# Will this change to a Trainium2 kernel pass its check?

The kernel runs 3 model parts in a row (siglip, confl, internlm) on the 8 cores of one Trainium2 chip. It is written with Tile and Bass and kept as a source tree under src/, which a build step joins into one file. The check builds it, runs it in the instruction-level simulator with the race detector on, and compares the outputs with a reference. The source before the change passes.

## The change

~~~diff
--- a/src/common/exchange.py
+++ b/src/common/exchange.py
@@ -5,4 +5,8 @@
     return nc.gpsimd.remote_dma_broadcast_einops(out, src, remote_sem=sem, local_sem=s.sent, rearrange="R (S i) u f -> S (R i) u f")
 def prepare(nc, s):
     nc.gpsimd.remote_sem_update_broadcast(s.hello, s.sent, release=[])
+def mark(nc, s, i, *waits):
+    for w in waits:
+        nc.gpsimd.wait_ge(*w)
+    nc.gpsimd.remote_sem_update_broadcast(getattr(s, f"diag{i}"), s.sent, release=[])
 
--- a/src/common/sems.py
+++ b/src/common/sems.py
@@ -6,7 +6,7 @@
 cv_act sent norm_in2 kt_pe kt_act il_pe il_dve il_act il_sq fold_dve il_fold
 fold_pe fold_w fold_k hand_pe y_dve""".split()
 HALVES = ["own_pe", "own_dve", "own_act", "res_in"]
-REMOTE = ["gat0", "gat1", "sct00", "sct01", "sct10", "sct11", "conv", "yout0", "yout1", "yout2", "last", "free", "hello"]
+REMOTE = ["gat0", "gat1", "sct00", "sct01", "sct10", "sct11", "conv", "yout0", "yout1", "yout2", "last", "free", "hello", "diag0", "diag1", "diag2", "diag3", "diag4"]
 class Sems:
     def __init__(self, tc):
         for n in LOCAL:
--- a/src/prologue.py
+++ b/src/prologue.py
@@ -42,6 +42,9 @@
     values = lambda *r: iplan.values(nc, a, stream, ins, *r)
     weights = lambda *r: iplan.weights(nc, a, stream, ins, range(*r))
     nc.sync.wait_ge(s.vec_pe, 4)
+    for i in range(5):
+        nc.sync.wait_ge(getattr(s, f"diag{i}"), 16)
+        nc.sync.nop()
     wait(s.gat[1], 2)
     cplan.norms(nc, a, s, rows)
     cplan.load(nc, a, stream, ins)
--- a/src/schedule.py
+++ b/src/schedule.py
@@ -178,7 +178,7 @@
         nc.scalar.wait_ge(s.yout2, 16 * 4)
         nc.scalar.wait_ge(s.il_dve, 13)
         nc.scalar.nop().then_inc(s.fin3, 1)
-        nc.gpsimd.wait_ge(s.sent, 16 * (1 + 24 + 14 + 16 + 4 + 4))
+        nc.gpsimd.wait_ge(s.sent, 16 * (1 + 5 + 24 + 14 + 16 + 4 + 4))
         nc.gpsimd.wait_ge(s.hello, 16)
         nc.gpsimd.wait_ge(s.last, 16 * 4)
         nc.gpsimd.nop().then_inc(s.fin2, 1)
--- a/src/siglip/attn.py
+++ b/src/siglip/attn.py
@@ -1,4 +1,4 @@
-from src.common import attention, mlp
+from src.common import attention, exchange, mlp
 from src.siglip import chain, plan
 from src.siglip.config import D, DH
 def run(nc, a, s, stream):
@@ -12,6 +12,11 @@
     attention.run(nc, a, s, 0, q, k, v, mix, lambda hd: a["qkvb"][0:DH, 4 + hd : 5 + hd], DH, 0, 5, {8: half0[0:3], 9: half0[3:6]})
     mlp.down(project(nc, a, s, stream, 1), {})
     chain.loaded(nc, s, stream)
+    exchange.mark(nc, s, 0, (s.dn_act, 8), (s.dn_dve, 4))
+    exchange.mark(nc, s, 1, (s.norm_in, 128))
+    exchange.mark(nc, s, 2, stream.at(plan.BO), stream.at(plan.BD))
+    exchange.mark(nc, s, 3, (s.own_pe[0], 2))
+    exchange.mark(nc, s, 4, (s.own_dve[0], 3))
     chain.collect(nc, a, s, 0)
 def project(nc, a, s, stream, h):
     lhs = lambda m, u: a["mixT"][:, m, h * 256 + u * 128 : h * 256 + u * 128 + 128]
~~~

## Review

The diff adds exchange.mark with five remote semaphore broadcasts placed in src/siglip/attn.py before chain.collect, and five waits on nc.sync in src/prologue.py. This look at src/prologue.py around the hunk asks which instructions stand ahead of and behind the new sync waits, and what loads the sync queue issues there.

~~~text
$ cat -n src/prologue.py | sed -n '1,70p'
1	from src.common import consts, exchange, vectors
2	from src.common.exchange import ARRIVE
3	from src.confl import plan as cplan
4	from src.internlm import plan as iplan
5	from src.siglip import entry, qkv
6	from src.siglip import plan as splan
7	def first(nc, a, s, stream, ins, vs, vc, vt):
8	    pid = nc.scalar.partition_id()
9	    entry.load(nc, a, s, ins, pid)
10	    splan.vectors(vs, ins)
11	    vectors.load(nc.sync, vs, a["rowS"], s.vec_in, slice(splan.FIRST))
12	    splan.load(nc, a, stream, ins)
13	    consts.make(nc, a, s)
14	    exchange.prepare(nc, s)
15	    cplan.vectors(vc, vt, ins)
16	    iplan.vectors(vc, vt, ins)
17	    cplan.vectors_pid(vc, ins, pid)
18	    vectors.load(nc.sync, vs, a["rowS"], s.vec_in1, slice(splan.FIRST, None))
19	    vectors.load(nc.sync, vt, a["rowT"], s.vec_in3)
20	    vectors.load(nc.sync, vc, a["rowC"], s.vec_in2, slice(-cplan.PIDS))
21	    vectors.load(nc.scalar, vc, a["rowC"], s.vec_in2, slice(-cplan.PIDS, None))
22	    nc.tensor.wait_ge(s.con_dve, 1)
23	    ps = a.f32(7, vs.w)
24	    vectors.columns(nc, a, vs, a["rowS"], ps, (s.vec_in, 16 * splan.FIRST), s.vec_pe, slice(0, 18))
25	    nc.vector.wait_ge(s.vec_pe, 1)
26	    nc.vector.tensor_copy(a["biasA"][:, :], ps[:, 0:9])
27	    nc.vector.tensor_copy(a["gainA"][:, :], ps[:, 9:18]).then_inc(s.col_dve, 1)
28	    return pid
29	def small(nc, a, s, stream, ins):
30	    for eng in (nc.scalar, nc.gpsimd):
31	        eng.wait_ge(s.gat[1], ARRIVE)
32	    splan.load_norm(nc, a, s, ins)
33	    splan.load_rows(nc, a, stream, ins)
34	    cplan.load_rows(nc, a, stream, ins)
35	def weights(nc, a, s, stream, ins):
36	    nc.sync.wait_ge(s.gat[1], ARRIVE)
37	    splan.load_rest(nc, a, s, stream, ins)
38	    cplan.load_first(nc, a, stream, ins)
39	def later(nc, a, s, stream, ins, rows):
40	    wait = lambda sem, n: nc.sync.wait_ge(sem, ARRIVE * n)
41	    keys = lambda *r: iplan.keys(nc, a, stream, ins, range(*r))
42	    values = lambda *r: iplan.values(nc, a, stream, ins, *r)
43	    weights = lambda *r: iplan.weights(nc, a, stream, ins, range(*r))
44	    nc.sync.wait_ge(s.vec_pe, 4)
45	    wait(s.gat[1], 2)
46	    cplan.norms(nc, a, s, rows)
47	    cplan.load(nc, a, stream, ins)
48	    wait(s.sct[0][1], 2)
49	    keys(0, 3)
50	    wait(s.sct[1][1], 2)
51	    keys(3, 5)
52	    wait(s.sct[0][1], 3)
53	    keys(5, 6)
54	    wait(s.gat[1], 4)
55	    cplan.load_last(nc, a, stream, ins, cplan.F2UP)
56	    values(0, 2)
57	    keys(6, 7)
58	    wait(s.gat[1], 5)
59	    weights(1, 3)
60	    keys(7, 8)
61	    wait(s.conv, 1)
62	    weights(1)
63	    wait(s.sct[1][1], 5)
64	    cplan.load_last(nc, a, stream, ins, cplan.F2DOWN)
65	    wait(s.sct[1][1], 6)
66	    iplan.last(nc, a, stream, ins)
67	    values(2, 3)
68	    values(3, 4)
69	    wait(s.gat[1], 7)
70	    values(4, 6)
~~~

The lines of src/prologue.py put the new waits in later() after vec_pe 4 and before gat[1] 2, cplan.norms and cplan.load; splan.load_rest and load_norm are issued earlier in weights and small. This look at src/schedule.py, a hunk of the diff, asks where attn.run is called and in which order the calls after it stand.

~~~text
$ cat -n src/schedule.py | sed -n '1,75p'
1	from concourse import mybir
2	from src import prologue
3	from src.common import mlp, outputs, own, plan, vectors
4	from src.common.arena import Arena
5	from src.common.exchange import ARRIVE
6	from src.common.sems import Sems
7	from src.common.stream import Stream
8	from src.common.warm import table, warm
9	from src.confl import attn, chain, conv, ff, tables
10	from src.confl import plan as cplan
11	from src.confl import qkv as cqkv
12	from src.internlm import keys, mix, scores, spread
13	from src.internlm import qkv as iqkv
14	from src.siglip import attn as sattn
15	from src.siglip import chain as schain
16	from src.siglip import ff as sff
17	from src.siglip import start
18	ACT = mybir.ActivationFunctionType
19	BF = mybir.dt.bfloat16
20	def blocks(nc, a, s, stream, ins, pid, vs, vc, full, norms):
21	    S, C = (lambda n: a["vecS"][:, vs.col[n] :]), (lambda n: a["vecC"][:, vc.col[n] :])
22	    C1 = lambda n: C(n)[:, 0:1]
23	    key = lambda c: keys.chunk(nc, a, s, stream, c, (4, 7))
24	    got = lambda h, k, factor, seeded=False: chain.collect(nc, a, s, h, k, factor, seeded)
25	    take = lambda h: chain.handover(nc, a, s, h, 1, 288)
26	    go = lambda h, k, n: chain.settle(nc, a, s, h, k, n)
27	    out = lambda h, k: own.launch(nc, a, s, h, k, 256)
28	    keep = lambda h, k: own.save(nc, a, s, h, k, 256)
29	    sattn.run(nc, a, s, stream)
30	    table(nc, a, ACT.Gelu_apprx_tanh, 0)
31	    cplan.norm_rows(nc, s, ins, norms)
32	    warm(nc, a, 5, 4)
33	    schain.settle(nc, a, s, 0)
34	    own.launch(nc, a, s, 0, 0, 288)
35	    schain.collect(nc, a, s, 1)
36	    warm(nc, a, 4, 4)
37	    schain.settle(nc, a, s, 1)
38	    own.launch(nc, a, s, 1, 0, 288)
39	    warm(nc, a, 7, 4)
40	    up_bias = a["vecS"][:, vs.col["b_up"] : vs.col["b_up"] + 4], S("b_up_t")
41	    sff.up(nc, a, s, stream, 0, up_bias, {})
42	    cplan.load_gated(nc, a, s, ins, pid)
43	    tables.loaded(nc, s, stream)
44	    tables.expand(nc, a, s, stream, a["taps"])
45	    cqkv.clear(nc, a, s)
46	    sff.down(nc, a, s, stream, 0, {})
47	    sff.up(nc, a, s, stream, 1, up_bias, {3: lambda: take(0), 4: lambda: go(0, 1, 0)})
48	    sff.down(nc, a, s, stream, 1, {1: lambda: out(0, 1)})
49	    table(nc, a, ACT.Silu, 1)
50	    tables.turn(nc, a, s)
51	    warm(nc, a, 3, 4)
52	    up1 = lambda h, hooks: ff.up(nc, a, s, stream, h, "f1", 10 + 4 * h, 3, C("b_f1up"), cplan.F1UP, hooks)
53	    down1 = lambda h, hooks: ff.down(nc, a, s, stream, h, "f1", 10 + 4 * h, (24 + 4 * h, 20 + 4 * h, 4), cplan.F1DOWN, hooks)
54	    up1(0, {2: lambda: take(1), 3: lambda: go(1, 1, 0)})
55	    down1(0, {0: lambda: out(1, 1)})
56	    nc.tensor.wait_ge(s.tab_dve, 3)
57	    key(0)
58	    nc.tensor.wait_ge(s.up_act, 14)
59	    up1(1, {2: lambda: got(0, 2, 0.5), 3: lambda: go(0, 2, 1)})
60	    down1(1, {})
61	    nc.gpsimd.wait_ge(s.sct[1][1], ARRIVE * 3)
62	    out(0, 2)
63	    own.seed(nc, a, s, 1, 2, 256)
64	    key(1)
65	    got(1, 2, 0.5, True)
66	    go(1, 2, 1)
67	    nc.tensor.wait_ge(s.kt_act, 4)
68	    cqkv.project(nc, a, s, stream, 0, 4, C1)
69	    out(1, 2)
70	    cqkv.rotate(nc, a, s, 0)
71	    warm(nc, a, 12, 5)
72	    cqkv.project(nc, a, s, stream, 1, 4, C1)
73	    table(nc, a, ACT.Exp, 2)
74	    cqkv.rotate(nc, a, s, 1)
75	    keep(1, 2)
~~~

The lines of src/schedule.py show sattn.run at line 29, then norm_rows, schain.settle(0) at 33 and own.launch(0, 0, 288) at 34; the calls of small, weights and later lie outside them. This look at src/siglip/attn.py, a hunk of the diff, asks what run calls just before chain.collect.

~~~text
$ cat -n src/siglip/attn.py | sed -n '1,40p'
1	from src.common import attention, mlp
2	from src.siglip import chain, plan
3	from src.siglip.config import D, DH
4	def run(nc, a, s, stream):
5	    q = lambda hd, t: a["qT"][:, hd, t * 128 : t * 128 + 128]
6	    k = lambda hd: a["kT"][:, hd, :]
7	    v = lambda c, hd: a["V"][:, c, hd * DH : hd * DH + DH]
8	    mix = lambda hd, h: a["mixT"][0:DH, hd, h * 256 : h * 256 + 256]
9	    for sem in (s.qk_dve, s.qk_act, s.v_act, s.v_dve):
10	        nc.tensor.wait_ge(sem, 2)
11	    half0 = project(nc, a, s, stream, 0)
12	    attention.run(nc, a, s, 0, q, k, v, mix, lambda hd: a["qkvb"][0:DH, 4 + hd : 5 + hd], DH, 0, 5, {8: half0[0:3], 9: half0[3:6]})
13	    mlp.down(project(nc, a, s, stream, 1), {})
14	    chain.loaded(nc, s, stream)
15	    chain.collect(nc, a, s, 0)
16	def project(nc, a, s, stream, h):
17	    lhs = lambda m, u: a["mixT"][:, m, h * 256 + u * 128 : h * 256 + u * 128 + 128]
18	    ready = [(s.at_x, 2 * h + 1), (s.at_x, 2 * h + 2)]
19	    return mlp.steps(nc, a, s, h, (6 * h, 4 * h, 2 * h), D, lhs, [128, 128], a["sw_o"], ready, stream.at(plan.WO), (1, 4), banks=(2, 3, 0, 1))
~~~

The diff makes gpsimd wait for own_pe[0] 2, own_dve[0] 3, dn_act 8, dn_dve 4 and norm_in 128 inside attn.run, ahead of own.launch at src/schedule.py line 34. This grep over src/ asks where these semaphores are incremented and where they are waited on.

~~~text
$ grep -rnE 'own_pe|own_dve|dn_act|dn_dve|norm_in\b' src
src/internlm/spread.py:13:    nc.tensor.wait_ge(s.own_dve[1], own_done)
src/common/mlp.py:36:        s.pieces[bank] = (s.dn_dve, copied(q + 1)[1]) if on_dve else (s.dn_act, copied(q + 1)[0])
src/common/mlp.py:45:        (eng.tensor_copy(out, ps) if on_dve else eng.copy(out, ps)).then_inc(s.dn_dve if on_dve else s.dn_act, 1)
src/common/mlp.py:55:    nc.gpsimd.wait_ge(s.dn_act, copies[0])
src/common/mlp.py:56:    nc.gpsimd.wait_ge(s.dn_dve, copies[1])
src/common/own.py:20:    t.wait_ge(s.own_dve[h], 2 * k + 2)
src/common/own.py:32:    i.then_inc(s.own_pe[h], 1)
src/common/own.py:36:    v.wait_ge(s.own_pe[h], 2 * k + 2)
src/common/own.py:49:    v.scalar_tensor_tensor(mv[:, 1:2], mv[:, 0:1], mv[:, 0:1], mv[:, 1:2], ALU.mult, ALU.add).then_inc(s.own_dve[h], 1)
src/common/own.py:51:    nc.tensor.wait_ge(s.own_dve[h], 2 * k + 3)
src/common/own.py:52:    nc.tensor.matmul(stat(a, h), a["gsum"][:, :], a["mv"][:, h, :], start=False, stop=True, skip_group_check=True).then_inc(s.own_pe[h], 1)
src/common/own.py:55:    v.wait_ge(s.own_pe[h], 2 * k + 3)
src/common/own.py:68:    v.transpose(a[f"hsend{h}"][:, 0:W].rearrange("p (c t) -> p c t", c=K), xn.rearrange("p (q c) -> p c q", c=K)).then_inc(s.own_dve[h], 1)
src/common/own.py:70:    nc.scalar.wait_ge(s.own_dve[h], 2 * k + 4)
src/common/own.py:73:    nc.gpsimd.wait_ge(s.own_dve[h], 2 * k + 4)
src/common/sems.py:1:LOCAL = """zero up_pe up_act dn_pe dn_act dn_dve at_s at_m at_e at_r at_p at_t
src/common/sems.py:5:rot_act tab_pe tab_dve norm_in row_in glu_pe glu_act glu_dve cv_pe cv_dve cv_tr
src/common/sems.py:8:HALVES = ["own_pe", "own_dve", "own_act", "res_in"]
src/confl/chain.py:13:    v.wait_ge(s.own_pe[h], 2 * k + 2)
src/siglip/chain.py:7:    nc.vector.wait_ge(s.norm_in, 128)
src/siglip/plan.py:24:        spread(nc.gpsimd, a["normS"][:, i, :], ins[f"siglip_{n}"], s.norm_in)
src/siglip/qkv.py:43:            t.wait_ge(s.own_dve[1], 2)
~~~

The grep found own_pe incremented at src/common/own.py lines 32 and 52 and own_dve at 49 and 68; norm_in 128 is awaited at src/siglip/chain.py line 7. Hazards: gpsimd blocking before own.launch or the handover, sync behind it, a lost or shared count, queue order. This look asks what must precede lines 32, 49 and 52 of own.py.

~~~text
$ cat -n src/common/own.py | sed -n '1,80p'
1	from concourse import mybir
2	from src.common import exchange
3	from src.common.exchange import ARRIVE
4	from src.common.rsqrt import rsqrt1
5	ALU = mybir.AluOpType
6	BANK = 5
7	BIAS = (0, 1, 4, 5, 6, 7)
8	DIRECT = ((3, 4), (2, 3, 4, 5))
9	HALVED = (2, 5)
10	def place(a, h, k, W):
11	    return a.f32(BANK + h, W) if k in DIRECT[h] else a["xown"][:, h, 0:W]
12	def ones(a, h, k):
13	    return (a["selh"], a["selgh"]) if k in DIRECT[h] and k in HALVED else (a["sel"], a["selg"])
14	def stat(a, h):
15	    return a.bank[BANK + h][:, 500:502]
16	def epsilon(nc, a, h, k, first):
17	    return nc.tensor.matmul(stat(a, h), a["ones1"][:, :], a["eps"][:, int(k > 0), :], start=first, stop=False, skip_group_check=True)
18	def seed(nc, a, s, h, k, W):
19	    t, ps, direct = nc.tensor, a.f32(BANK + h, W), k in DIRECT[h]
20	    t.wait_ge(s.own_dve[h], 2 * k + 2)
21	    t.wait_ge(s.own_act[h], sum(j < k for j in DIRECT[h]))
22	    if direct:
23	        t.matmul(ps, a["ident32"][:, :], a["xown"][:, h, 0:W], start=True, stop=False, skip_group_check=True)
24	    epsilon(nc, a, h, k, not direct)
25	    t.matmul(ps, ones(a, h, k)[1][:, :], a["brow"][:, BIAS[k], 0:W], start=False, stop=False, skip_group_check=True)
26	def total(nc, a, s, h, k, W):
27	    t, ps, recv, sel = nc.tensor, a.f32(BANK + h, W), a[f"recv{h}"], ones(a, h, k)[0]
28	    for u in range(2):
29	        t.wait_ge(s.sct[h][u], ARRIVE * (k + 1))
30	        for g in range(4):
31	            i = t.matmul(ps[32 * g : 32 * g + 32, :], sel[:, u, :], recv[:, u, g * W : g * W + W], start=False, stop=u == 1, skip_group_check=True)
32	    i.then_inc(s.own_pe[h], 1)
33	def add(nc, a, s, h, k, W, factor):
34	    v, x = nc.vector, a["xown"][:, h, 0:W]
35	    v.drain()
36	    v.wait_ge(s.own_pe[h], 2 * k + 2)
37	    if k not in DIRECT[h]:
38	        v.scalar_tensor_tensor(x, a.f32(BANK + h, W), factor, x, ALU.mult, ALU.add)
39	        v.drain()
40	def update(nc, a, s, h, k, W, factor=1.0):
41	    add(nc, a, s, h, k, W, factor)
42	    rows(nc, a, s, h, place(a, h, k, W))
43	def rows(nc, a, s, h, x):
44	    v, st, mv = nc.vector, a["st"][:, h, :], a["mv"][:, h, :]
45	    v.bn_stats(st, x)
46	    v.drain()
47	    v.bn_aggr(mv, st)
48	    v.drain()
49	    v.scalar_tensor_tensor(mv[:, 1:2], mv[:, 0:1], mv[:, 0:1], mv[:, 1:2], ALU.mult, ALU.add).then_inc(s.own_dve[h], 1)
50	def average(nc, a, s, h, k):
51	    nc.tensor.wait_ge(s.own_dve[h], 2 * k + 3)
52	    nc.tensor.matmul(stat(a, h), a["gsum"][:, :], a["mv"][:, h, :], start=False, stop=True, skip_group_check=True).then_inc(s.own_pe[h], 1)
53	def moments(nc, a, s, h, k):
54	    v, ps, tot = nc.vector, stat(a, h), a["tot"][:, h, :]
55	    v.wait_ge(s.own_pe[h], 2 * k + 3)
56	    v.tensor_scalar(tot[:, 2:3], ps[:, 0:1], ps[:, 0:1], ps[:, 1:2], ALU.mult, ALU.subtract)
57	    return ps[:, 0:1], rsqrt1(v, tot[:, 2:3], a["nw"][:, h, :])
58	def normalize(nc, a, s, h, k, W, gain, bias):
59	    v, xn, tmp = nc.vector, a[f"xn{h}"][:, 0:W], a[f"tmp{h}"][:, 0:W]
60	    mean, r = moments(nc, a, s, h, k)
61	    v.scalar_tensor_tensor(tmp, place(a, h, k, W), mean, gain, ALU.subtract, ALU.mult)
62	    v.drain()
63	    v.scalar_tensor_tensor(xn, tmp, r, bias, ALU.mult, ALU.add)
64	    turn(nc, a, s, h, W)
65	def turn(nc, a, s, h, W):
66	    v, xn, K = nc.vector, a[f"xn{h}"][:, 0:W], W // 32
67	    v.drain()
68	    v.transpose(a[f"hsend{h}"][:, 0:W].rearrange("p (c t) -> p c t", c=K), xn.rearrange("p (q c) -> p c q", c=K)).then_inc(s.own_dve[h], 1)
69	def save(nc, a, s, h, k, W):
70	    nc.scalar.wait_ge(s.own_dve[h], 2 * k + 4)
71	    nc.scalar.copy(a["xown"][:, h, 0:W], place(a, h, k, W)).then_inc(s.own_act[h], 1)
72	def launch(nc, a, s, h, k, W, hold=True):
73	    nc.gpsimd.wait_ge(s.own_dve[h], 2 * k + 4)
74	    exchange.gather(nc, s, a[f"hall{h}"][:, :, 0:W], a[f"hsend{h}"][:, 0:W], s.gat[h])
75	    if hold:
76	        nc.gpsimd.wait_ge(s.gat[h], ARRIVE * (k + 2))
~~~

Lines 26 to 32 of own.py: total increments own_pe after sct waits on the tensor engine; line 49, reached from update at line 42, increments own_dve after add; no gpsimd instruction stands in lines 26 to 49; launch names gpsimd at lines 73 and 76. This look at src/common/mlp.py, from the dn_act and dn_dve waits of the grep at lines 55 and 56, asks what gpsimd does there and in which order.

~~~text
$ cat -n src/common/mlp.py | sed -n '1,64p'
1	from concourse import mybir
2	from src.common import exchange, tokens
3	from src.common.exchange import ARRIVE
4	ACT = mybir.ActivationFunctionType
5	def up(nc, a, s, h, n, K, w, sizes, func, bias, arrived, loaded, hooks):
6	    t, hall, hid = nc.tensor, a[f"hall{h}"], a[f"hid{h}"]
7	    t.wait_ge(s.gat[h], ARRIVE * arrived)
8	    t.wait_ge(*loaded)
9	    for m, rows in enumerate(sizes):
10	        ps = a.f32((n + m) % 2, 256)
11	        free(nc, s, (n + m) % 2)
12	        if n + m > 1:
13	            t.wait_ge(s.up_act, n + m - 1)
14	        for c in range(K):
15	            i = t.matmul(ps[0:rows, :], w(c, m), tokens.half(hall, c), start=c == 0, stop=c == K - 1)
16	        i.then_inc(s.up_pe, 1)
17	        nc.scalar.wait_ge(s.up_pe, n + m + 1)
18	        nc.scalar.activation(hid[0:rows, m, :], ps[0:rows, :], func, bias=bias(m)[0:rows, 0:1]).then_inc(s.up_act, 1)
19	        hooks.get(m, lambda: None)()
20	def pieces(D):
21	    return [(u, lo, min(512, D - lo)) for u in range(2) for lo in range(0, D, 512)]
22	def free(nc, s, bank):
23	    if bank in s.pieces:
24	        nc.tensor.wait_ge(*s.pieces.pop(bank))
25	def steps(nc, a, s, h, n, D, lhs, sizes, w, ready, loaded, dve=(), later=None, banks=(2, 3)):
26	    t, part, count = nc.tensor, a[f"part{h}"], len(pieces(D)) // 2
27	    def copied(q):
28	        mine = sum(p in dve for p in range(q))
29	        return n[1] + q - mine, n[2] + mine
30	    def step(q, u, lo, cols):
31	        if q == 0:
32	            t.wait_ge(*loaded)
33	        bank = banks[(n[0] + q) % len(banks)]
34	        free(nc, s, bank)
35	        ps, on_dve = a.f32(bank, cols), q in dve
36	        s.pieces[bank] = (s.dn_dve, copied(q + 1)[1]) if on_dve else (s.dn_act, copied(q + 1)[0])
37	        for m, rows in enumerate(sizes):
38	            if q == 0 or (u == 1 and lo == 0):
39	                t.wait_ge(*ready[m] if q == 0 else ready[-1])
40	            i = t.matmul(ps, lhs(m, u), w[0:rows, m, lo : lo + cols], start=m == 0, stop=m == len(sizes) - 1)
41	        i.then_inc(s.dn_pe, 1)
42	        eng = nc.vector if on_dve else nc.scalar
43	        eng.wait_ge(s.dn_pe, n[0] + q + 1)
44	        out = part[:, u, lo : lo + cols]
45	        (eng.tensor_copy(out, ps) if on_dve else eng.copy(out, ps)).then_inc(s.dn_dve if on_dve else s.dn_act, 1)
46	        if q % count == count - 1:
47	            send = lambda: scatter(nc, a, s, h, u, D, copied(q + 1))
48	            send() if later is None else later.append(send)
49	    return [lambda q=q, p=p: step(q, *p) for q, p in enumerate(pieces(D))]
50	def down(todo, hooks):
51	    for q, step in enumerate(todo):
52	        step()
53	        hooks.get(q, lambda: None)()
54	def scatter(nc, a, s, h, u, D, copies):
55	    nc.gpsimd.wait_ge(s.dn_act, copies[0])
56	    nc.gpsimd.wait_ge(s.dn_dve, copies[1])
57	    exchange.scatter(nc, s, a[f"recv{h}"][:, u : u + 1, 0:D], a[f"part{h}"][:, u : u + 1, 0:D], s.sct[h][u])
~~~

Lines 55 to 57 of mlp.py show scatter waiting on dn_act and dn_dve on gpsimd before each send, so mark 0 repeats waits of that kind. The marks also wait for stream.at(plan.BO) and stream.at(plan.BD). This look at src/siglip/plan.py, which the grep pointed to, asks which queue loads BO and BD and norm_in, and after which waits.

~~~text
$ cat -n src/siglip/plan.py | sed -n '1,65p'
1	from src.common.vectors import spread
2	from src.siglip.config import DH
3	WQ, WK, WV, BO, BD, UP, DOWN, DOWN_T, WO = range(9)
4	FIRST = 2
5	def vectors(vec, ins):
6	    g = lambda n: ins[f"siglip_{n}"]
7	    for n in ("b_a", "g_a"):
8	        vec.add(n, g(n), 9)
9	    for n in ("b_q", "b_k", "b_v"):
10	        vec.add(n, g(n), 1, 2)
11	    vec.add("b_up", g("b_up")[0:512], 4)
12	    vec.add("b_up_t", g("b_up")[512:538])
13	def rows(w, k):
14	    return w.rearrange("(p c) n -> p c n", c=k)
15	def load(nc, a, stream, ins):
16	    g = lambda n: ins[f"siglip_{n}"]
17	    for i, n in enumerate(("w_q", "w_k", "w_v")):
18	        stream.load(nc.scalar, WQ + i, a["sw_qkv"][:, i, :, :], rows(g(n), 9))
19	def load_rows(nc, a, stream, ins):
20	    for i, n in ((BO, "b_o"), (BD, "b_down")):
21	        stream.load(nc.scalar, i, a["brow"][:, i - BO, :], ins[f"siglip_{n}"].rearrange("(g w) -> g w", g=4))
22	def load_norm(nc, a, s, ins):
23	    for i, n in enumerate(("g_m", "b_m")):
24	        spread(nc.gpsimd, a["normS"][:, i, :], ins[f"siglip_{n}"], s.norm_in)
25	def load_rest(nc, a, s, stream, ins):
26	    g = lambda n: ins[f"siglip_{n}"]
27	    put = lambda i, out, in_: stream.load(nc.sync, i, out, in_)
28	    nc.sync.wait_ge(s.zero, 1)
29	    put(WO, a["sw_o"][0:DH, :, :], g("w_o").rearrange("(h p) n -> p h n", p=DH))
30	    put(UP, a["sw_up"][:, :, :], rows(g("w_up"), 9))
31	    put(DOWN, a["sw_down"][:, 0:4, :], rows(g("w_down")[0:512, :], 4))
32	    put(DOWN_T, a["sw_down"][0:26, 4, :], g("w_down")[512:538, :])
~~~

The lines of src/siglip/plan.py show BO and BD on nc.scalar (line 21), norm_in on nc.gpsimd (line 24) and WO on nc.sync after zero (line 29). Marks 3 and 4 wait for own_pe[0] 2 and own_dve[0] 3. This look at src/siglip/chain.py asks which calls raise those counts, and on which engines, after the marks.

~~~text
$ cat -n src/siglip/chain.py | sed -n '1,40p'
1	from src.common import own
2	from src.siglip import plan
3	from src.siglip.config import W
4	def loaded(nc, s, stream):
5	    for load in (plan.BO, plan.BD):
6	        nc.tensor.wait_ge(*stream.at(load))
7	    nc.vector.wait_ge(s.norm_in, 128)
8	def collect(nc, a, s, h):
9	    own.seed(nc, a, s, h, 0, W)
10	    own.total(nc, a, s, h, 0, W)
11	    own.update(nc, a, s, h, 0, W)
12	def settle(nc, a, s, h):
13	    own.average(nc, a, s, h, 0)
14	    own.normalize(nc, a, s, h, 0, W, a["normS"][:, 0, :], a["normS"][:, 1, :])
~~~

Lines 5 to 14 of src/siglip/chain.py name no gpsimd instruction; collect reaches tensor and vector code in own.py. Open: intermediate waits on sent, the arrival count behind hello and diag, the semaphore supply, and where small runs. This grep over src/ asks who waits on sent, hello and remote names, and where small, weights and later are called.

~~~text
$ grep -rnE '\bsent\b|hello|REMOTE|LOCAL|HALVES|ARRIVE =|alloc_sem|prologue\.|prepare\(|remote_|trigger|setattr|blocks\(|cleanup|sem_clear' src
src/prologue.py:14:    exchange.prepare(nc, s)
src/schedule.py:20:def blocks(nc, a, s, stream, ins, pid, vs, vc, full, norms):
src/schedule.py:166:        pid = prologue.first(nc, a, s, stream, ins, vs, vc, vt)
src/schedule.py:167:        start.run(nc, a, s, stream, a["vecS"][:, vs.col["b_q"] :], lambda: prologue.columns(nc, a, s, vs, vt, vc),
src/schedule.py:168:                  lambda: prologue.small(nc, a, s, stream, ins))
src/schedule.py:169:        prologue.weights(nc, a, s, stream, ins)
src/schedule.py:170:        prologue.later(nc, a, s, stream, ins, norms[:, :])
src/schedule.py:171:        blocks(nc, a, s, stream, ins, pid, vs, vc, full, norms[:, :])
src/schedule.py:181:        nc.gpsimd.wait_ge(s.sent, 16 * (1 + 24 + 14 + 16 + 4 + 4))
src/schedule.py:182:        nc.gpsimd.wait_ge(s.hello, 16)
src/internlm/mix.py:50:        outputs.send_blocks(nc, s, a["y2all"][:, 2 * g : 2 * g + 2, :], y2[rows, :], s.last)
src/common/outputs.py:6:        nc.gpsimd.remote_dma_broadcast_einops(out, part, remote_sem=sem, local_sem=s.sent, repeat="R u i w -> S R u i w")
src/common/outputs.py:7:def send_blocks(nc, s, every, src, sem):
src/common/outputs.py:9:    nc.gpsimd.remote_dma_broadcast_einops(every, part, remote_sem=sem, local_sem=s.sent, repeat="R q i w -> S (R i) q w")
src/common/stream.py:4:        self.ring, self.place = [tc.alloc_semaphore(f"load{i}") for i in range(RING)], {}
src/common/exchange.py:1:ARRIVE = 16
src/common/exchange.py:3:    return nc.gpsimd.remote_dma_broadcast_einops(out, src, remote_sem=sem, local_sem=s.sent, repeat="R p f -> S p R f")
src/common/exchange.py:5:    return nc.gpsimd.remote_dma_broadcast_einops(out, src, remote_sem=sem, local_sem=s.sent, rearrange="R (S i) u f -> S (R i) u f")
src/common/exchange.py:6:def prepare(nc, s):
src/common/exchange.py:7:    nc.gpsimd.remote_sem_update_broadcast(s.hello, s.sent, release=[])
src/common/sems.py:1:LOCAL = """zero up_pe up_act dn_pe dn_act dn_dve at_s at_m at_e at_r at_p at_t
src/common/sems.py:6:cv_act sent norm_in2 kt_pe kt_act il_pe il_dve il_act il_sq fold_dve il_fold
src/common/sems.py:8:HALVES = ["own_pe", "own_dve", "own_act", "res_in"]
src/common/sems.py:9:REMOTE = ["gat0", "gat1", "sct00", "sct01", "sct10", "sct11", "conv", "yout0", "yout1", "yout2", "last", "free", "hello"]
src/common/sems.py:12:        for n in LOCAL:
src/common/sems.py:13:            setattr(self, n, tc.alloc_semaphore(n))
src/common/sems.py:14:        for n in HALVES:
src/common/sems.py:15:            setattr(self, n, [tc.alloc_semaphore(f"{n}{h}") for h in range(2)])
src/common/sems.py:16:        for n in REMOTE:
src/common/sems.py:17:            setattr(self, n, tc.alloc_semaphore(n, fresh=True))
~~~

The grep shows small inside start.run at src/schedule.py lines 167 and 168, before blocks at 171, and sent awaited at line 181 alone among its matches. BO and BD come through stream semaphores kept in a ring (src/common/stream.py line 4). This grep of lib asks where semaphore supply, fresh allocation and remote_sem_update_broadcast are defined.

~~~text
$ grep -rnE 'fresh|def remote_sem_update_broadcast|NUM_SEM|num_sem|MAX_SEM|max_sem|semaphores? (available|left|exhaust)|out of sem|free_sem' lib/concourse
(library or docs, not printed)
~~~

That grep pointed to lib/concourse/tile_rust.pyi lines 734 to 749, on alloc_semaphore with its fresh argument and on fresh_semaphores_left; the number of ids was not shown. Mark 2 waits on stream.at for BO and BD. This look at src/common/stream.py asks whether a ring semaphore can be raised by later loads and what at returns.

~~~text
$ cat -n src/common/stream.py | sed -n '1,40p'
1	RING = 16
2	class Stream:
3	    def __init__(self, tc):
4	        self.ring, self.place = [tc.alloc_semaphore(f"load{i}") for i in range(RING)], {}
5	    def at(self, key):
6	        i = self.place[key]
7	        return self.ring[i % RING], 16 * (i // RING + 1)
8	    def load(self, eng, key, out, in_):
9	        assert key not in self.place, key
10	        i = self.place[key] = len(self.place)
11	        if i >= RING:
12	            eng.wait_ge(self.ring[i % RING], 16 * (i // RING))
13	        eng.dma_start(out=out, in_=in_).then_inc(self.ring[i % RING], 16)
~~~

Lines 8 to 13 of stream.py show a reused ring semaphore rising only after the earlier load has landed, so the BO and BD counts stay valid. Open: how far one broadcast raises a diag semaphore on each core, and limits on back-to-back broadcasts. This grep of docs asks what is said of the remote semaphore update.

~~~text
$ grep -rnE 'remote_sem_update|remote_sem|local_sem|release=|remote_dma_broadcast|fresh' docs
(library or docs, not printed)
~~~

That look settled neither how far one remote semaphore broadcast raises a count nor whether several in a row are limited. Those points and the semaphore supply stay open. The question for the run is whether the changed kernel passes.

## Verdict

1. The change adds seven gpsimd waits and five broadcasts before chain.collect, and five diag waits on sync in later().
2. Gpsimd block: mark 0 waits like scatter (mlp.py 55-56). norm_in, BO and BD are loaded on gpsimd and scalar (siglip/plan.py 21, 24) in small, handed to start.run (schedule.py 167-168) ahead of blocks (171). own_pe[0] 2 and own_dve[0] 3 come from tensor and vector (own.py 32, 49) once sct has arrived; the sends of half 0 stand before the marks on gpsimd (mlp.py 46-48, attn.py 11-13). No cycle appears there.
3. Sync block: the load_rest loads, WO among them, are issued before later() (schedule.py 169-170). The next wait, gat[1] 2, needs own.launch(1, 0) (schedule.py 38), which follows the marks on gpsimd. The diag waits therefore hold sync behind nothing later than that.
4. Counts: own_pe and own_dve only rise by ordered steps in own.py; a reused ring slot waits for the earlier load (stream.py 11-13). In the grep sent is awaited only at schedule.py 181, raised by 16 * 5.
5. Memory: no tile is moved, read or written by the marks.
6. Open: the arrival value of a diag broadcast and the fresh semaphore supply. Both follow hello's form (exchange.py 7, wait 16 at schedule.py 182) and are likely sound. The weightiest risk, deadlock, should not fire.

Forecast: passes.

## The check

~~~text
tile_stack_siglip_confl_internlm.py: 41 modules, 1538 lines
Relative error of output 0 in the simulator: 3.650e-03
Relative error of output 1 in the simulator: 4.978e-03
Relative error of output 2 in the simulator: 6.475e-03
1 passed
~~~

## What the pass rests on

The run passed with relative errors of 3.650e-03, 4.978e-03 and 6.475e-03, so the open arrival count and semaphore supply did not fail. Safety likely rests most on the sync order: load_rest issues WO before the diag waits. The question is whether the kernel deadlocks when those waits stand ahead of that load.

In the passing kernel sync issues splan.load_rest, with WO at src/siglip/plan.py line 29, before it waits for diag0 to diag4. The tensor engine waits for WO in mlp.steps, and its matmuls lead to dn_act and dn_dve, which mark 0 awaits on gpsimd. With the loop moved into weights ahead of load_rest, sync waits for marks that need WO, and WO waits behind sync. The kernel should stop in a cycle of waits on each core.

~~~diff
--- a/src/prologue.py
+++ b/src/prologue.py
@@ -34,6 +34,9 @@
     cplan.load_rows(nc, a, stream, ins)
 def weights(nc, a, s, stream, ins):
     nc.sync.wait_ge(s.gat[1], ARRIVE)
+    for i in range(5):
+        nc.sync.wait_ge(getattr(s, f"diag{i}"), 16)
+        nc.sync.nop()
     splan.load_rest(nc, a, s, stream, ins)
     cplan.load_first(nc, a, stream, ins)
 def later(nc, a, s, stream, ins, rows):
@@ -42,9 +45,6 @@
     values = lambda *r: iplan.values(nc, a, stream, ins, *r)
     weights = lambda *r: iplan.weights(nc, a, stream, ins, range(*r))
     nc.sync.wait_ge(s.vec_pe, 4)
-    for i in range(5):
-        nc.sync.wait_ge(getattr(s, f"diag{i}"), 16)
-        nc.sync.nop()
     wait(s.gat[1], 2)
     cplan.norms(nc, a, s, rows)
     cplan.load(nc, a, stream, ins)
~~~

Deadlock, likely in the run: sync waits for diag0, the tensor engine waits for the load semaphore of WO, and gpsimd waits for dn_act in the first scatter.

~~~text
tile_stack_siglip_confl_internlm.py: 41 modules, 1538 lines
E   concourse.bass_interp.DeadlockException: Deadlock detected!
Core 6 deadlocked waiting for Sem190 (diag0), sem=0 is_ge 16 in I-685
Core 6 deadlocked waiting for Sem105 (dn_act), sem=0 is_ge 2 in I-987
Core 6 deadlocked waiting for Sem206 (load11), sem=0 is_ge 16 in I-972
Core 6 deadlocked waiting for Sem104 (dn_pe), sem=0 is_ge 1 in I-977
Core 6 deadlocked waiting for Sem104 (dn_pe), sem=0 is_ge 2 in I-981
(cores stuck: [0, 1, 2, 3, 4, 5, 6, 7]; every core's waits and its program are in check.log)
1 failed
~~~

## Why

The changed kernel passes. In src/schedule.py prologue.weights precedes prologue.later, so sync issues WO through splan.load_rest before it waits for diag0 to diag4. In mlp.steps the tensor engine waits for WO, its matmuls raise dn_pe, the copies raise dn_act and dn_dve, and gpsimd waits for those before each scatter and in mark 0. With the diag loop moved ahead of load_rest, all 8 cores got stuck; core 6 waited for diag0, dn_act, dn_pe and load11, likely WO's semaphore. The runs do not isolate the place of the marks on gpsimd, behind the scatters of both halves. In these runs the kernel held with WO issued on sync ahead of sync's waits for signals that depend on WO, and deadlocked with such waits ahead of WO.

Read before the verdict: src/prologue.py:1-70, src/schedule.py:1-75, src/siglip/attn.py:1-40, src/common/own.py:1-80, src/common/mlp.py:1-64, src/siglip/plan.py:1-65, src/siglip/chain.py:1-40, src/common/stream.py:1-40.
